# Will this change to a Trainium2 kernel pass its check?

The kernel runs 3 model parts in a row (ditl, mixerb, mamba370) on the 8 cores of one Trainium2 chip. It is written with Tile and Bass and kept as a source tree under src/, which a build step joins into one file. The check builds it, runs it in the instruction-level simulator with the race detector on, and compares the outputs with a reference. The source before the change passes.

## The change

~~~diff
--- a/src/ditl/attention.py
+++ b/src/ditl/attention.py
@@ -11,6 +11,7 @@
     sb, pe, act, dve = prog.sb, prog.pe, prog.act, prog.dve
     with prog.section("attention") as sec:
         a = Attention(prog, sec)
+        warm = lambda n: idle.keep_warm(prog, sec, S_BANKS[0], n)
         a.scores(0, 1, 2)
         v = [qkv.values(prog, sec, 0)]
         a.scores(3)
@@ -23,37 +24,34 @@
         a.exponentials(1)
         v.append(qkv.values(prog, sec, 3))
         a.ready = qkv.copy_values(prog, 1, v[3])
-        a.exped[2] = mod.rest(prog, sec, a.exped[2])
+        a.scores(4)
         a.values(0)
         a.values(1)
         a.scale("b")
+        a.exped[2] = mod.rest(prog, sec, a.exped[2])
+        a.turn("b")
+        a.scores(5)
         a.lent = own.turn(prog, sec, a.filled[1])
-        a.turn("b")
-        a.scores(4, 5, 6, 7)
+        a.scores(6, 7)
         a.rows(2)
+        warm(1)
+        a.rows(3, dve)
         a.exponentials(2)
-        a.rows(3, dve)
-        idle.keep_warm(prog, sec, S_BANKS[0], 1)
         a.exponentials(3)
+        warm(1)
+        a.values(2)
+        a.values(3)
+        a.scale("a")
+        a.turn("a")
         queries = [a.queries(g) for g in range(4)]
         sec.hold(pe, *queries, *prog.both("kz"), sb("val"), sb("ident"), sb("neg_max"), *prog.both("probT"), sb("mixed"))
         sec.hold(act, *queries, *prog.both("probT"), *prog.banks.pairs)
         sec.hold(dve, sb("stat2"), sb("neg_max"), sb("val"), sb("mixed"), sb("qz_a1"), *prog.banks.pairs)
-def attend_rest(prog):
-    sb = prog.sb
-    with prog.section("attention_a") as sec:
-        a = Attention(prog, sec)
-        a.values(2)
-        a.values(3)
-        a.scale("a")
-        a.turn("a")
-        sec.hold(prog.pe, sb("val"), sb("ident"), *prog.both("probT"), sb("mixed"))
-        sec.hold(prog.dve, sb("stat2"), sb("mixed"), prog.banks.pair(O_BANKS[0] // 2))
 class Attention:
     def __init__(self, prog, sec):
         self.prog, self.sec = prog, sec
         self.max, self.filled, self.exped, self.valued = {}, {}, {}, {}
-        self.ready, self.tiles = None, 0
+        self.tiles = 0
     def queries(self, group):
         return self.prog.sb(f"qz_{'ba'[group // 2]}{group % 2}")
     def scores(self, *units):
@@ -92,7 +90,7 @@
     def values(self, group):
         prog, nc, sb, pe, head = self.prog, self.prog.nc, self.prog.sb, self.prog.pe, group % 2
         prob = sb(f"probT_{head}")
-        pe.after(self.exped.get(2 * group + 1), self.ready)
+        pe.after(self.exped[2 * group + 1], self.ready, self.sent if group == 2 else None)
         for i in range(2):
             out = prog.banks.f32(O_BANKS[i])[:, head * 66 : head * 66 + 65]
             for kt in range(4):
@@ -113,5 +111,6 @@
         for i in range(2):
             inst = nc.tensor.transpose(out[:, i, :], sb("mixed")[:, i, :], sb("ident")[:])
         dve.after(pe.up(inst))
-        self.sec.free(dve.up(nc.vector.tensor_copy(dest[:].rearrange("p (b r) t -> p b (r t)", b=2), out)), dest)
+        self.sent = dve.up(nc.vector.tensor_copy(dest[:].rearrange("p (b r) t -> p b (r t)", b=2), out))
+        self.sec.free(self.sent, dest)
 
--- a/src/ditl/loads.py
+++ b/src/ditl/loads.py
@@ -23,7 +23,7 @@
     down = ins["ditl_w_down"]
     mats = [matrix(sb(n), m, run=1024) for n, m in (("w_o", ins["ditl_w_o"][:, :]), ("w_up", ins["ditl_w_up"][:, :]),
                                                     ("w_dn_0", down[0:256, :]), ("w_dn_1", down[256:512, :]))]
-    return [(mod, parts)] + mats
+    return [(mod, parts)] + mats[:2], mats[2:]
 def sliced(prog):
     sb, ins, pid = prog.sb, prog.ins, prog.rank["pool"]
     own = [(sb("xo")[32 * i : 32 * i + 32, :], ins["ditl_x"][bass.ds(pid * 32 + 256 * i, 32), :]) for i in range(2)]
--- a/src/ditl/plan.py
+++ b/src/ditl/plan.py
@@ -11,15 +11,14 @@
 def attend(prog):
     attention.attend(prog)
     prog.exchange.gather("mod_b", prog.sb("mod_mine_b"))
-    prog.exchange.scatter("mix_b", prog.sb("mixT_b"))
+    for half in "ba":
+        prog.exchange.scatter("mix_" + half, prog.sb("mixT_" + half))
     mod.add_rest(prog)
     own.biases(prog)
 def project(prog):
     exchange, sb = prog.exchange, prog.sb
     proj.first(prog)
     exchange.gather("h2_b", sb("h2_b"))
-    attention.attend_rest(prog)
-    exchange.scatter("mix_a", sb("mixT_a"))
     proj.second(prog)
     for name in ("root_b", "h2_a", "root_a"):
         exchange.gather(name, sb(name))
--- a/src/ditl/proj.py
+++ b/src/ditl/proj.py
@@ -20,9 +20,9 @@
 def second(prog):
     sb, pe, dve = prog.sb, prog.pe, prog.dve
     with prog.section("proj_a") as sec:
+        done = attend_out(prog, sec, "a")
         rooted = deviation(prog, sec, sb("root_b"), range(FT), EPS, SQUARE_BANK)
         fold.scale(prog, sec)
-        done = attend_out(prog, sec, "a")
         rounded = residual(prog, sec, "a", done)
         fold.bias(prog, sec)
         centered = center(prog, sec, sb("h2_a"), sb("x1h_a"), SUM_BANK, rounded)
--- a/src/schedule.py
+++ b/src/schedule.py
@@ -62,7 +62,7 @@
         exchange.settle("sp", ["w_in", "w_om", "cd1", "cu1", "td1", "vec_b"])
         mamba.finish(prog)
 def load_ditl(prog):
-    prog.stream.run("loads_ditl", ditl_loads.rest(prog), after=prog.sb("mod_all_a"))
+    prog.stream.run("loads_ditl", ditl_loads.rest(prog)[0], after=prog.sb("mod_all_a"))
 def load_own(prog):
     vec = prog.sb("vec_b")
     prog.read_rank("pool")
@@ -71,7 +71,7 @@
 def load_down(prog):
     vec = prog.sb("vec_b")
     vectors = vector_rows(vec, mixerb_loads.vectors(prog.ins)) + mamba_loads.vectors(prog, vec)
-    loads = [(vec, vectors)] + mixerb_loads.rows(prog) + mixerb_loads.block(prog, 0, run=1024)[0:3]
+    loads = ditl_loads.rest(prog)[1] + [(vec, vectors)] + mixerb_loads.rows(prog) + mixerb_loads.block(prog, 0, run=1024)[0:3]
     prog.stream.run("loads_down", loads, after=prog.sb("h2_all_b"))
 def load_later(prog):
     loads = mixerb_loads.block(prog, 0)[3:] + mamba_loads.heads(prog) + mixerb_loads.block(prog, 1)[0:3]
~~~

## Review

The change moves the second attention half into attend, splits the weight loads and reorders proj.second. This read of src/ditl/attention.py is to show which waits, banks and holds the attention code has before the change.

~~~text
$ cat -n src/ditl/attention.py | sed -n '1,80p'
1	from concourse import mybir
2	from src.common import idle
3	from src.ditl import mod, own, qkv
4	from src.ditl.config import HALF, ROW_AT
5	ALU, ACTF, BF16 = mybir.AluOpType, mybir.ActivationFunctionType, mybir.dt.bfloat16
6	X = mybir.AxisListType.X
7	UNITS = [(qt, head) for half in (1, 0) for head in (0, 1) for qt in (2 * half, 2 * half + 1)]
8	S_BANKS, ST_BANKS, O_BANKS = (0, 1, 2), (3, 4, 5), (6, 7)
9	TURN_AT = 512
10	def attend(prog):
11	    sb, pe, act, dve = prog.sb, prog.pe, prog.act, prog.dve
12	    with prog.section("attention") as sec:
13	        a = Attention(prog, sec)
14	        a.scores(0, 1, 2)
15	        v = [qkv.values(prog, sec, 0)]
16	        a.scores(3)
17	        a.rows(0)
18	        v.append(qkv.values(prog, sec, 1))
19	        a.exponentials(0)
20	        a.rows(1)
21	        v.append(qkv.values(prog, sec, 2))
22	        qkv.copy_values(prog, 0, v[1])
23	        a.exponentials(1)
24	        v.append(qkv.values(prog, sec, 3))
25	        a.ready = qkv.copy_values(prog, 1, v[3])
26	        a.exped[2] = mod.rest(prog, sec, a.exped[2])
27	        a.values(0)
28	        a.values(1)
29	        a.scale("b")
30	        a.lent = own.turn(prog, sec, a.filled[1])
31	        a.turn("b")
32	        a.scores(4, 5, 6, 7)
33	        a.rows(2)
34	        a.exponentials(2)
35	        a.rows(3, dve)
36	        idle.keep_warm(prog, sec, S_BANKS[0], 1)
37	        a.exponentials(3)
38	        queries = [a.queries(g) for g in range(4)]
39	        sec.hold(pe, *queries, *prog.both("kz"), sb("val"), sb("ident"), sb("neg_max"), *prog.both("probT"), sb("mixed"))
40	        sec.hold(act, *queries, *prog.both("probT"), *prog.banks.pairs)
41	        sec.hold(dve, sb("stat2"), sb("neg_max"), sb("val"), sb("mixed"), sb("qz_a1"), *prog.banks.pairs)
42	def attend_rest(prog):
43	    sb = prog.sb
44	    with prog.section("attention_a") as sec:
45	        a = Attention(prog, sec)
46	        a.values(2)
47	        a.values(3)
48	        a.scale("a")
49	        a.turn("a")
50	        sec.hold(prog.pe, sb("val"), sb("ident"), *prog.both("probT"), sb("mixed"))
51	        sec.hold(prog.dve, sb("stat2"), sb("mixed"), prog.banks.pair(O_BANKS[0] // 2))
52	class Attention:
53	    def __init__(self, prog, sec):
54	        self.prog, self.sec = prog, sec
55	        self.max, self.filled, self.exped, self.valued = {}, {}, {}, {}
56	        self.ready, self.tiles = None, 0
57	    def queries(self, group):
58	        return self.prog.sb(f"qz_{'ba'[group // 2]}{group % 2}")
59	    def scores(self, *units):
60	        prog, nc, sb, pe, dve = self.prog, self.prog.nc, self.prog.sb, self.prog.pe, self.prog.dve
61	        for u in units:
62	            (qt, head), out = UNITS[u], prog.banks.f32(S_BANKS[u % 3])
63	            pe.after(self.max.get(u - 3), self.filled.get((u - 3) // 2), self.lent if u == 6 else None)
64	            m = pe.up(nc.tensor.matmul(out, self.queries(u // 2)[:, qt % 2 * 128 : (qt % 2 + 1) * 128], sb(f"kz_{head}")[:], start=True, stop=True))
65	            dve.after(m)
66	            self.max[u] = dve.up(nc.vector.tensor_reduce(sb("neg_max")[:, u : u + 1], out, X, ALU.max, negate=True))
67	    def rows(self, group, lane=None):
68	        prog, nc, sb, pe, lane = self.prog, self.prog.nc, self.prog.sb, self.prog.pe, lane or self.prog.act
69	        at, bank = ROW_AT[group % 2], prog.banks.f32(S_BANKS[(2 * group + 1) % 3])
70	        pe.after(self.max[2 * group + 1])
71	        for i in range(2):
72	            u = 2 * group + i
73	            inst = nc.tensor.matmul(bank[at : at + 1, i * 128 : (i + 1) * 128], sb("neg_max")[:, u : u + 1], sb("ident")[:], start=True, stop=True)
74	        lane.after(pe.up(inst))
75	        dst, src = self.queries(group)[at : at + 1, :], bank[at : at + 1, 0:HALF]
76	        self.filled[group] = lane.up(nc.scalar.copy(dst, src) if lane is prog.act else nc.vector.tensor_copy(dst, src))
77	    def exponentials(self, group):
78	        prog, nc, sb, pe, act, head = self.prog, self.prog.nc, self.prog.sb, self.prog.pe, self.prog.act, group % 2
79	        prob = sb(f"probT_{head}")
80	        pe.after(self.filled[group])
~~~

Lines 26 to 37 gave the old order, and lines 8 and 63 the banks and score waits; they did not show how exped and prob are filled or what turn does. What do exponentials, values, scale and turn read, write and wait on?

~~~text
$ cat -n src/ditl/attention.py | sed -n '77,125p'
77	    def exponentials(self, group):
78	        prog, nc, sb, pe, act, head = self.prog, self.prog.nc, self.prog.sb, self.prog.pe, self.prog.act, group % 2
79	        prob = sb(f"probT_{head}")
80	        pe.after(self.filled[group])
81	        for pair in range(2):
82	            n = self.tiles
83	            self.tiles += 1
84	            out = prog.banks.f32(ST_BANKS[n % 3])
85	            pe.after(self.exped.get(n - 3))
86	            for i in range(2):
87	                kt = 2 * pair + i
88	                inst = nc.tensor.matmul(out[:, i * HALF : (i + 1) * HALF], sb(f"kz_{head}")[:, kt * 128 : (kt + 1) * 128], self.queries(group)[:],
89	                                        start=True, stop=True)
90	            act.after(pe.up(inst), self.valued.get(group - 2))
91	            self.exped[n] = act.up(nc.scalar.activation(prob[:, 2 * pair : 2 * pair + 2, :].rearrange("p k q -> p (k q)"), out, ACTF.Exp))
92	    def values(self, group):
93	        prog, nc, sb, pe, head = self.prog, self.prog.nc, self.prog.sb, self.prog.pe, group % 2
94	        prob = sb(f"probT_{head}")
95	        pe.after(self.exped.get(2 * group + 1), self.ready)
96	        for i in range(2):
97	            out = prog.banks.f32(O_BANKS[i])[:, head * 66 : head * 66 + 65]
98	            for kt in range(4):
99	                inst = nc.tensor.matmul(out, prob[:, kt, i * 128 : (i + 1) * 128], sb("val")[:, kt, head, 0:65], start=kt == 0, stop=kt == 3)
100	        self.valued[group] = pe.up(inst)
101	    def scale(self, half):
102	        prog, nc, sb, dve = self.prog, self.prog.nc, self.prog.sb, self.prog.dve
103	        out = prog.banks.wide(O_BANKS[0] // 2, 132).rearrange("p b (h e) -> p b h e", h=2)
104	        inv = sb("stat2")[:].rearrange("p (b h) -> p b h", b=2)
105	        dve.after(self.valued[1 if half == "b" else 3])
106	        dve.after(dve.up(nc.vector.reciprocal(inv, out[:, :, :, 64])))
107	        self.scaled = dve.up(nc.vector.tensor_tensor(sb("mixed")[:].rearrange("p b (h e) -> p b h e", h=2), out[:, :, :, 0:64],
108	                                                     inv.unsqueeze(3).to_broadcast([128, 2, 2, 64]), ALU.mult))
109	    def turn(self, half):
110	        prog, nc, sb, pe, dve = self.prog, self.prog.nc, self.prog.sb, self.prog.pe, self.prog.dve
111	        dest, out = sb("mixT_" + half), prog.banks.pair(O_BANKS[0] // 2)[:].bitcast(BF16).rearrange("p (b c) -> p b c", b=2)[:, :, TURN_AT : TURN_AT + 128]
112	        pe.after(self.scaled)
113	        for i in range(2):
114	            inst = nc.tensor.transpose(out[:, i, :], sb("mixed")[:, i, :], sb("ident")[:])
115	        dve.after(pe.up(inst))
116	        self.sec.free(dve.up(nc.vector.tensor_copy(dest[:].rearrange("p (b r) t -> p b (r t)", b=2), out)), dest)
~~~

What does mod.rest wait on, and which banks and tiles does it use?

~~~text
$ cat -n src/ditl/mod.py | sed -n '1,80p'
1	from concourse import mybir
2	from src.common import idle
3	ALU, X = mybir.AluOpType, mybir.AxisListType.X
4	BANK, COND_BANK = 6, 4
5	REST_BANK = 5
6	FIRST = {"a": 0, "b": 16}
7	def project(prog, sec):
8	    nc, sb, pe, act = prog.nc, prog.sb, prog.pe, prog.act
9	    w, cond, mine, ps = sb("w_mod_a"), sb("cond"), sb("mod_mine_a"), prog.banks.f32(BANK)
10	    idle.table(prog, "silu")
11	    row, col = sb("cond_in"), prog.banks.f32(COND_BANK)[:, 0:1]
12	    m = pe.up(nc.tensor.matmul(col, row[:], sb("ones_row")[0:1, 0:1], start=True, stop=True))
13	    sec.free(m, row, sb("ones_row"))
14	    act.after(m)
15	    m = act.up(nc.scalar.activation(cond[:], col, mybir.ActivationFunctionType.Silu))
16	    sec.free(m, prog.banks.pair(COND_BANK // 2))
17	    pe.after(m)
18	    for g in range(mine.shape[1]):
19	        inst = nc.tensor.matmul(ps[:, g : g + 1], w[:, g * 128 : (g + 1) * 128], cond[:], start=True, stop=True)
20	    m = pe.up(inst)
21	    sec.free(m, w, cond)
22	    act.after(m)
23	    m = act.up(nc.scalar.copy(mine[:], ps[:, 0 : mine.shape[1]]))
24	    sec.free(m, mine, prog.banks.pair(BANK // 2))
25	    idle.table(prog, "exp")
26	def rest(prog, sec, free):
27	    nc, sb = prog.nc, prog.sb
28	    prog.pe.after(free)
29	    w, cond, mine, ps = sb("w_mod_b"), sb("cond"), sb("mod_mine_b"), prog.banks.f32(REST_BANK)
30	    for g in range(mine.shape[1]):
31	        inst = nc.tensor.matmul(ps[:, g : g + 1], w[:, g * 128 : (g + 1) * 128], cond[:], start=True, stop=True)
32	    m = prog.pe.up(inst)
33	    sec.free(m, w, cond)
34	    prog.act.after(m)
35	    m = prog.act.up(nc.scalar.copy(mine[:], ps[:, 0 : mine.shape[1]]))
36	    sec.free(m, mine)
37	    return m
38	def add_up(prog, sec, part):
39	    nc, sb, dve = prog.nc, prog.sb, prog.dve
40	    every, first = sb("mod_all_" + part), FIRST[part]
41	    out = sb("mod")[:, first : first + every.shape[2]]
42	    dve.after(dve.up(nc.vector.tensor_reduce(out, every[:].rearrange("p r g -> p g r"), X, ALU.add)))
43	    m = dve.up(nc.vector.tensor_tensor(out, out, sb("col_m")[:, first : first + every.shape[2]], ALU.add))
44	    sec.free(m, every, sb("col_m"), sb("mod"))
45	    return m
46	def first(prog):
47	    with prog.section("mod_a") as sec:
48	        project(prog, sec)
49	def add_rest(prog):
50	    with prog.section("mod_sum") as sec:
51	        add_up(prog, sec, "b")
52	def add_ones(prog):
53	    nc, col, pool = prog.nc, prog.sb("col_m"), prog.pool
54	    with prog.section("mod_ones") as sec:
55	        for c in (1, 4):
56	            m = pool.up(nc.gpsimd.tensor_scalar(col[:, 8 * c : 8 * c + 8], col[:, 8 * c : 8 * c + 8], 1.0, None, ALU.add))
57	        sec.free(m, col)
58	def view(prog):
59	    return prog.sb("mod")[:].rearrange("p (c t) -> p c t", c=6)
~~~

The attention code borrows a value named lent from own.turn. Which bank does own.turn use, and what does it wait on?

~~~text
$ cat -n src/ditl/own.py | sed -n '1,80p'
1	from concourse import mybir
2	from src.ditl.mod import view
3	from src.ditl.config import B_DN, FT, GATE2, SHIFT2
4	ALU = mybir.AluOpType
5	BANK = 0
6	def turn(prog, sec, free):
7	    nc, sb, pe, act = prog.nc, prog.sb, prog.pe, prog.act
8	    xo, xoT, bank = sb("xo"), sb("xoT"), prog.banks.b16(BANK)
9	    pe.after(free)
10	    for ft in range(FT):
11	        inst = nc.tensor.transpose(bank[:, ft * 64 : (ft + 1) * 64], xo[:, ft * 128 : (ft + 1) * 128], sb("ident")[0:64, 0:64])
12	    m = pe.up(inst)
13	    sec.free(m, xo)
14	    act.after(m)
15	    copied = act.up(nc.scalar.copy(xoT[:].rearrange("p f t -> p (f t)"), bank[:, 0:512]))
16	    sec.free(copied, xoT)
17	    return copied
18	def biases(prog):
19	    nc, sb, pool = prog.nc, prog.sb, prog.pool
20	    mod, col, gated = view(prog), sb("col_a"), sb("gated")
21	    with prog.section("own_biases") as sec:
22	        nc.gpsimd.tensor_copy(sb("shift2")[:], mod[:, SHIFT2, :])
23	        m = pool.up(nc.gpsimd.tensor_tensor(gated[:], mod[:, GATE2, :], col[:, B_DN : B_DN + 8], ALU.mult))
24	        sec.free(m, sb("mod"), col, gated, sb("shift2"))
~~~

exponentials uses banks 3 to 5, values and turn use 6 and 7, mod.rest uses 5, and own.turn uses bank 0 after filled[1]. Hazards to settle: warm(1) in bank 0 right after rows(2), where PE has waited max[5] but maybe not max[6] of scores(6); a values(2) overwrite of banks 6 and 7; probT reuse; mod.rest in bank 5 later; the stream split and its semaphore counts. What does keep_warm write, and does it wait for anything before it writes bank 0?

~~~text
$ cat -n src/common/idle.py | sed -n '1,60p'
1	SETS = {"silu": "silu_and_others", "exp": "natural_log_exp_and_others", "gelu": "gelu_apprx_tanh_and_others"}
2	def table(prog, name):
3	    prog.nc.scalar.preload_act_table_set(SETS[name])
4	def keep_warm(prog, sec, bank, n):
5	    for _ in range(n):
6	        inst = prog.nc.tensor.matmul(prog.banks.f32(bank), prog.sb("zeros")[:, 0:128], prog.sb("zeros")[:], start=True, stop=True)
7	    sec.free(prog.pe.up(inst), prog.sb("zeros"), prog.banks.pair(bank // 2))
~~~

The meaning of after and up decides whether max[6] is covered. Where are the engine lanes, sections, holds and frees defined?

~~~text
$ grep -rnE 'def (after|up|free|hold|section|run|settle|scatter|gather)\b' src
src/ditl/ffn.py:11:def up(prog, half):
src/mixerb/channel_mix.py:6:def run(prog, sec, block, mixed):
src/mixerb/channel_mix.py:11:    def up(m):
src/schedule.py:14:def run(tc, ins, outs):
src/common/stream.py:13:    def run(self, name, loads, queue="sp", after=None):
src/common/lanes.py:6:    def up(self, inst):
src/common/lanes.py:10:    def after(self, *marks):
src/common/lanes.py:23:    def free(self, mark, *tensors):
src/common/lanes.py:25:    def hold(self, lane, *tensors):
src/common/exchange.py:25:    def gather(self, name, mine):
src/common/exchange.py:28:    def scatter(self, name, mine):
src/common/exchange.py:37:    def settle(self, queue, loaded):
src/common/program.py:20:    def section(self, name):
src/mamba370/plan.py:7:def run(prog):
~~~

keep_warm at src/common/idle.py lines 4 to 7 writes the whole named bank and adds no wait, so only earlier PE waits can protect scores unit 6 in bank 0. How do lanes count marks, and does after on max[5] cover max[6]?

~~~text
$ cat -n src/common/lanes.py | sed -n '1,60p'
1	ENGINES = ("pe", "act", "dve", "pool")
2	class Lane:
3	    def __init__(self, tc, name, engine):
4	        self.name, self.eng, self.n = name, engine, 0
5	        self.sem = tc.alloc_semaphore("lane_" + name)
6	    def up(self, inst):
7	        inst.then_inc(self.sem, 1)
8	        self.n += 1
9	        return (self, self.n)
10	    def after(self, *marks):
11	        for m in marks:
12	            if m is not None:
13	                self.eng.wait_ge(m[0].sem, m[1])
14	class Section:
15	    def __init__(self, prog, name):
16	        self.prog, self.name, self.done, self.held = prog, name, {}, []
17	    def __enter__(self):
18	        for lane in self.prog.lanes:
19	            lane.n = 0
20	        self.guard = self.prog.tc.tile_critical(name=self.name, done=self.done)
21	        self.guard.__enter__()
22	        return self
23	    def free(self, mark, *tensors):
24	        self.done.setdefault((mark[0].sem, mark[1]), []).extend(t[:] for t in tensors)
25	    def hold(self, lane, *tensors):
26	        self.held.append((lane, tensors))
27	    def loaded(self, sem, count, *tensors):
28	        self.done.setdefault((sem, count), []).extend(t[:] for t in tensors)
29	    def __exit__(self, kind, value, trace):
30	        if kind is None:
31	            for lane, tensors in [h for h in self.held if h[0].n]:
32	                self.free((lane, lane.n), *tensors)
33	            for lane in self.prog.lanes:
34	                if lane.n:
35	                    self.done.setdefault((lane.sem, lane.n), [])
36	        return self.guard.__exit__(kind, value, trace)
37	def make_lanes(tc):
38	    nc = tc.nc
39	    return [Lane(tc, n, e) for n, e in zip(ENGINES, (nc.tensor, nc.scalar, nc.vector, nc.gpsimd))]
~~~

Lane marks are plain counts per lane, wait_ge is issued exactly as asked (lanes.py lines 10 to 13), so max[5] does not cover max[6]. The split of the weight loads goes through the stream. How does the stream place loads, semaphores and waits?

~~~text
$ cat -n src/common/stream.py | sed -n '1,70p'
1	RING = {"sp": 5, "act": 4, "pool": 3}
2	class Queue:
3	    def __init__(self, tc, name, engine):
4	        self.engine = engine
5	        self.sems = [tc.alloc_semaphore(f"stream_{name}{i}") for i in range(RING[name])]
6	        self.paced = tc.alloc_semaphore(f"paced_{name}")
7	        self.issued, self.landed = 0, [0] * RING[name]
8	class Stream:
9	    def __init__(self, prog):
10	        self.prog = prog
11	        tc, nc = prog.tc, prog.nc
12	        self.queues = {n: Queue(tc, n, e) for n, e in (("sp", nc.sync), ("act", nc.scalar), ("pool", nc.gpsimd))}
13	    def run(self, name, loads, queue="sp", after=None):
14	        q, done = self.queues[queue], {}
15	        start = list(q.landed)
16	        with self.prog.tc.tile_critical(name=name, done=done):
17	            if after is not None:
18	                q.engine.keepalive_nop([q.engine.lower_ap(after[:])]).then_inc(q.paced, 1)
19	                done[(q.paced, 1)] = [after[:]]
20	            for tensor, pieces in loads:
21	                i = q.issued % len(q.sems)
22	                if q.landed[i] > start[i]:
23	                    q.engine.wait_ge(q.sems[i], q.landed[i] - start[i])
24	                for dst, src in pieces:
25	                    q.engine.dma_start(dst, src).then_inc(q.sems[i], 16)
26	                    q.landed[i] += 16
27	                done.setdefault((q.sems[i], q.landed[i] - start[i]), []).append(tensor[:])
28	                q.issued += 1
~~~

The schedule fixes when attend, project and the loads are issued. In which order do they run?

~~~text
$ cat -n src/schedule.py | sed -n '1,80p'
1	from src.common import consts, idle
2	from src.common.loading import vector_rows
3	from src.common.program import Program
4	from src.ditl import ffn, finish, qkv
5	from src.ditl import loads as ditl_loads
6	from src.ditl import plan as ditl
7	from src.mamba370 import loads as mamba_loads
8	from src.mamba370 import plan as mamba
9	from src.mamba370 import setup as mamba_setup
10	from src.mixerb import fold, gains
11	from src.mixerb import loads as mixerb_loads
12	from src.mixerb import plan as mixer
13	from src.mixerb import sums as mixer_sums
14	def run(tc, ins, outs):
15	    prog = Program(tc, ins, outs)
16	    with tc.manual_schedule(), prog.exchange.open() as handle:
17	        prog.exchange.attach(handle)
18	        sb, exchange = prog.sb, prog.exchange
19	        prog.stream.run("loads_vectors", ditl_loads.vectors(prog), "act")
20	        prog.stream.run("loads_first", ditl_loads.first(prog))
21	        consts.first(prog)
22	        qkv.frame(prog)
23	        ditl.modulate(prog)
24	        load_own(prog)
25	        load_ditl(prog)
26	        ditl.begin(prog)
27	        ditl.attend(prog)
28	        ditl.project(prog)
29	        consts.later(prog)
30	        load_down(prog)
31	        ditl.feed_forward(prog)
32	        exchange.let_pass("y0_all_b")
33	        exchange.gather("y0_rest", sb("y0_b")[:, 6:8, :])
34	        load_later(prog)
35	        gains.spread(prog, 0)
36	        fold.scale(prog, 0)
37	        fold.add_up(prog, 0)
38	        mixer.mix(prog, 0, sb("y0_all_b"))
39	        mamba_setup.diagonals(prog)
40	        ffn.down(prog, "a", 0)
41	        gains.spread(prog, 1)
42	        mixer.add(prog, 0, "x2", sb("y0_b")[:, 0:6, :], sb("x2_own"))
43	        load_last(prog)
44	        fold.scale(prog, 1)
45	        ffn.down(prog, "a", 1)
46	        fold.add_up(prog, 1)
47	        exchange.let_pass("x2_all")
48	        exchange.scatter_parts("part_a")
49	        mixer.mix(prog, 1, sb("x2_all"))
50	        idle.table(prog, "exp")
51	        mamba_setup.fold_gain(prog)
52	        finish.finish(prog, "a")
53	        mixer.add(prog, 1, "y1", sb("x2_own")[:], sb("y1"))
54	        mamba.share_stats(prog)
55	        exchange.let_pass("y1_all")
56	        exchange.gather("y0_a", sb("y0_a"))
57	        mamba_setup.join(prog)
58	        finish.store(prog, "b")
59	        mamba.run(prog)
60	        mixer_sums.store(prog)
61	        finish.store(prog, "a")
62	        exchange.settle("sp", ["w_in", "w_om", "cd1", "cu1", "td1", "vec_b"])
63	        mamba.finish(prog)
64	def load_ditl(prog):
65	    prog.stream.run("loads_ditl", ditl_loads.rest(prog), after=prog.sb("mod_all_a"))
66	def load_own(prog):
67	    vec = prog.sb("vec_b")
68	    prog.read_rank("pool")
69	    loads = ditl_loads.sliced(prog) + [(vec, mamba_loads.own_taps(prog, vec))] + mixerb_loads.own(prog)
70	    prog.stream.run("loads_own", loads, "pool")
71	def load_down(prog):
72	    vec = prog.sb("vec_b")
73	    vectors = vector_rows(vec, mixerb_loads.vectors(prog.ins)) + mamba_loads.vectors(prog, vec)
74	    loads = [(vec, vectors)] + mixerb_loads.rows(prog) + mixerb_loads.block(prog, 0, run=1024)[0:3]
75	    prog.stream.run("loads_down", loads, after=prog.sb("h2_all_b"))
76	def load_later(prog):
77	    loads = mixerb_loads.block(prog, 0)[3:] + mamba_loads.heads(prog) + mixerb_loads.block(prog, 1)[0:3]
78	    prog.stream.run("loads_later", loads, after=prog.sb("y0_all_b"))
79	def load_last(prog):
80	    prog.read_rank("sp")
~~~

Lines read so far show no wait on max[6] before the new warm(1). The race detector decides whether an unordered PE write and DVE read of bank 0 is reported. Where in lib is the race detector?

~~~text
$ grep -rnE 'race_detect|RaceDetect|data race|[Dd]etect.* race|happens.before' lib/concourse
(library or docs, not printed)
~~~

The grep pointed to lib/concourse/race_detector.pyi lines 2 to 241 and bass_interp.py. warm(1) and score unit 6 write and read the same bank 0. What does the detector check?

~~~text
$ cat -n lib/concourse/race_detector.pyi | sed -n '1,80p'
(library or docs, not printed)
~~~

Whether the feed-forward can wait for the late w_dn load is still open after schedule.py lines 30 and 31. Where does ffn.py read w_dn?

~~~text
$ cat -n src/ditl/ffn.py | sed -n '1,70p'
1	from concourse import mybir
2	from src.common import idle
3	from src.common.mlp import down_parts, rows_of, up_gelu
4	from src.common.elementwise import along
5	from src.ditl.config import FT, OWN
6	ALU = mybir.AluOpType
7	UP_BANKS, DOWN = (0, 1, 2, 3), ((4, (0, 1)), (5, (2, 3)), (6, (4, 5)), (7, (6, 7)))
8	def both(prog, half):
9	    with prog.section("ffn_" + half) as sec:
10	        _down(prog, sec, half, _up(prog, sec, half))
11	def up(prog, half):
12	    with prog.section("ffn_up_" + half) as sec:
13	        _up(prog, sec, half)
14	def down(prog, half, step):
15	    with prog.section(f"ffn_down_{half}{step}") as sec:
16	        _down(prog, sec, half, None, DOWN[2 * step : 2 * step + 2])
17	def _up(prog, sec, half):
18	    sb, h2, hid, root = prog.sb, prog.sb("h2_all_" + half), prog.sb("hid_" + half), prog.sb("root_all_" + half)
19	    idle.table(prog, "gelu")
20	    made = up_gelu(prog, sec, sb("w_up2"), [h2[:, :, ft, :] for ft in range(FT)], hid, sb("b_up")[:], UP_BANKS,
21	                   scale=(root[:].rearrange("p r t -> p (r t)"), sb("pre")))
22	    sec.hold(prog.act, hid, sb("b_up"), sb("pre"))
23	    sec.hold(prog.dve, root, sb("pre"))
24	    sec.hold(prog.pe, h2)
25	    return made
26	def _down(prog, sec, half, made, groups=DOWN):
27	    nc, sb, pool = prog.nc, prog.sb, prog.pool
28	    hid, x1 = sb("hid_" + half), sb("x1_" + half)
29	    w = prog.both("w_dn")
30	    down_parts(prog, sec, rows_of(w[0]) + rows_of(w[1]), hid, prog.both("part_" + half), made, groups)
31	    sec.hold(prog.pe, *w)
32	    if groups[-1] == DOWN[-1]:
33	        m = pool.up(nc.gpsimd.tensor_tensor(x1[:], x1[:], along(sb("gated")[:], OWN), ALU.add))
34	        sec.free(m, x1, sb("gated"))
~~~

race_detector.pyi lines 44 to 49 name a report, PsumBankConflict, for unordered accesses by two engines to the same 32-partition quadrant of a PSUM bank; a read counts too. ffn.py lines 29 to 31 read the down weights in the sections schedule.py issues after load_down, so the split load opens no gap there. Does the check report the unordered access to bank 0 by the first warm(1)?

## Verdict

1. The change issues warm(1) in bank 0 between rows(2) and rows(3, dve), moves the second half into attend, splits the loads and reorders proj.second.
2. Score unit 6 uses bank 0 (attention.py 62); DVE reads it in max[6] (66). Before, keep_warm followed rows(3), which waits on max[7] (70), later on DVE than max[6].
3. Now PE has waited on max[4] for unit 7 (63; filled[2] is not set) and on max[5] in rows(2). lanes.py 10-13 waits for exactly that count. keep_warm (idle.py 4-7) adds no wait and writes the whole of bank 0. PE write and DVE read are unordered: the hazard fires.
4. values(2) waits on sent, after scale and turn read banks 6 and 7, and values(3) follows it on PE: closed. probT is guarded by valued (90), bank 5 by exped[2] from mod.rest (37, 85), own.turn in bank 0 by filled[1] and lent (63).
5. ffn.py 29-31 reads w_dn after load_down (schedule.py 30, 31); stream.py 15-27 counts from each start.
6. Step 3 weighs most: a data race on PSUM bank 0.

Forecast: data race.

## The check

~~~text
tile_stack_ditl_mixerb_mamba370.py: 49 modules, 1919 lines
E   concourse.bass_interp.WorkerRaceCondition: Worker process crashed during simulation: 1 (exit code 1), 2 (exit code 1), 3 (exit code 1), 4 (exit code 1), 5 (exit code 1), 6 (exit code 1), 7 (exit code 1), 8 (exit code 1)
E   Worker 1 raised bass_rust.PsumBankConflict: PSUM bank conflict (core 0): DVE READ(pair0) and the earlier PE WRITE(pair0) both use PSUM bank 0, partitions 0-31, and nothing orders them: the earlier instruction is PE instruction #195 and engine DVE is only synchronized with PE instructions through #191. Two engines may not access one 2048-byte PSUM bank within the same 32-partition quadrant at the same time, reads included and whether or not their bytes overlap (here partitions 0-127 on PE and 0-127 on DVE): the bank is one single-ported RAM per partition and the hardware does not arbitrate. On trn2 the NEFF runs to completion and NRT reports TRAINIUM_NC_ERROR_TYPE_PSUM_COLLISION (NRT_EXEC_COMPLETED_WITH_ERR, code 1004), a colliding read can return corrupted data and a colliding Activation or DVE write is mostly dropped; measured for every pairing of a PE write, an Activation read or write and a DVE read or write in one block, clean across quadrants and across banks. Order the two with a semaphore wait, or put them on different banks. (neuron-cc's scheduler fences such pairs, in a 
E   Prior Instruction I-771 :  PE Matmult out=[dt.float32@pair0_set:[[1024, 128], [1, 512]]] in=[dt.bfloat16@timed_kernel/zeros_95_set:[[512, 128], [1, 512]], dt.bfloat16@timed_kernel/zeros_95_set:[[512, 128], [1, 128]]] start_tensor_calc=True stop_tensor_calc=True tile_size=(128, 128) tile_position=(0, 0)  update:S[lane_pe]++1 layer=timed_kernel
E   Current Instruction I-761 : DVE TensorReduce wait:S[lane_pe]>=31 out=[dt.bfloat16@timed_kernel/neg_max_129_set+6:[[8, 128], [1, 1]]] in=[dt.float32@pair0_set:[[1024, 128], [1, 512]]] op=AluOpType.max axis=AxisListType.X negate=True  update:S[lane_dve]++1 layer=timed_kernel
E   Prior WRITE AP: PhysicalAccessPattern(ap=[[1024, 128], [1, 512]], offset=0, dtype=dt.float32, dynamic_ap_info=None, memref='pair0', memsetref='pair0_set', shape_register=None, bass_ap=None)
E   Current READ AP: PhysicalAccessPattern(ap=[[1024, 128], [1, 512]], offset=0, dtype=dt.float32, dynamic_ap_info=None, memref='pair0', memsetref='pair0_set', shape_register=None, bass_ap=None)
E   Prior Instruction Traceback:
E     File "test_sim_stack_ditl_mixerb_mamba370.py", line 1161, in test_tile_stack_ditl_mixerb_mamba370
E       _rtest()
E     File "test_sim_stack_ditl_mixerb_mamba370.py", line 867, in test_tile_stack_ditl_mixerb_mamba370
E       _ret = tile_stack_ditl_mixerb_mamba370_kernel(tc, ins, outs)
E     File "src/main.py:8, in tile_stack_ditl_mixerb_mamba370_kernel
E       schedule__run(tc, ins, outs)
E     File "src/schedule.py:27, in schedule__run
E       ditl_plan__attend(prog)
E     File "src/ditl/plan.py:12, in ditl_plan__attend
E       ditl_attention__attend(prog)
E     File "src/ditl/attention.py:37, in ditl_attention__attend
E       warm(1)
E     File "src/ditl/attention.py:14, in <lambda>
E       warm = lambda n: common_idle__keep_warm(prog, sec, ditl_attention__S_BANKS[0], n)
E     File "src/common/idle.py:6, in common_idle__keep_warm
E       inst = prog.nc.tensor.matmul(prog.banks.f32(bank), prog.sb("zeros")[:, 0:128], prog.sb("zeros")[:], start=True, stop=True)
E   Current Instruction Traceback:
E     File "test_sim_stack_ditl_mixerb_mamba370.py", line 1161, in test_tile_stack_ditl_mixerb_mamba370
E       _rtest()
E     File "test_sim_stack_ditl_mixerb_mamba370.py", line 867, in test_tile_stack_ditl_mixerb_mamba370
E       _ret = tile_stack_ditl_mixerb_mamba370_kernel(tc, ins, outs)
E     File "src/main.py:8, in tile_stack_ditl_mixerb_mamba370_kernel
E       schedule__run(tc, ins, outs)
E     File "src/schedule.py:27, in schedule__run
E       ditl_plan__attend(prog)
E     File "src/ditl/plan.py:12, in ditl_plan__attend
E       ditl_attention__attend(prog)
E     File "src/ditl/attention.py:35, in ditl_attention__attend
E       a.scores(6, 7)
E     File "src/ditl/attention.py:64, in scores
E       self.max[u] = dve.up(nc.vector.tensor_reduce(sb("neg_max")[:, u : u + 1], out, ditl_attention__X, ditl_attention__ALU.max, negate=True))
E   (The other workers' errors are in this exception's `raised`, and on stderr.)
1 failed
~~~

## Finding the cause

The check answered that bank 0 is the conflict: PE instruction #195 from warm(1) at attention.py line 37 against the DVE reduce from scores(6, 7) at line 35. Every score reduce up to unit 6 is a lane_dve mark kept in a.max, so can a PE wait on a.max[6] before the first warm(1) order the two and let the whole check pass?

The PsumBankConflict names PSUM bank 0: the earlier PE write is the zeros matmul of keep_warm (idle.py line 6), issued by the first warm(1) at attention.py line 37; the DVE read is the reduce of scores(6, 7), line 64 of the changed file, with output column neg_max+6, which is unit 6. Unit 6 goes to S_BANKS[0]. Before warm(1), PE waited on max[4] for unit 7 and on max[5] in rows(2), so nothing made it wait for max[6]; keep_warm adds no wait. The old order put keep_warm after rows(3, dve), whose wait on max[7] also covered max[6]. The change moved a warm(1) ahead of rows(3, dve), and PE overwrote the scores of unit 6 before DVE had read them.

~~~diff
--- a/src/ditl/attention.py
+++ b/src/ditl/attention.py
@@ -34,6 +34,7 @@
         a.lent = own.turn(prog, sec, a.filled[1])
         a.scores(6, 7)
         a.rows(2)
+        pe.after(a.max[6])
         warm(1)
         a.rows(3, dve)
         a.exponentials(2)
~~~

The check likely passes. PE waits for the reduce of unit 6 before the first warm(1), and that reduce depends on PE work already issued, so the wait closes no cycle. The second warm(1) follows the wait on max[7], and no further conflict was found in the lines read.

~~~text
tile_stack_ditl_mixerb_mamba370.py: 49 modules, 1920 lines
Relative error of output 0 in the simulator: 2.399e-03
Relative error of output 1 in the simulator: 4.913e-03
Relative error of output 2 in the simulator: 6.450e-03
1 passed
~~~

## Why

The first warm(1) in src/ditl/attention.py stood between rows(2) and rows(3, dve). Through keep_warm it writes the whole of PSUM bank 0, in pair0, and adds no wait. DVE reads unit 6's scores from that bank in the reduce marked max[6], but PE had waited on lane_dve only up to max[5]. The check raised PsumBankConflict for that PE matmul and that DVE reduce. With pe.after(a.max[6]) put before the first warm(1) and the rest of the change kept, the check passed, which isolates the missing wait.

Carry away: after unit 6's scores in attend, keep_warm on bank 0 held where PE had first waited for unit 6's reduce, through max[7] in rows(3) before the change and through max[6] itself in the version that passed, and failed where PE had waited only to max[5].

Read before the verdict: src/ditl/attention.py:1-80, src/ditl/attention.py:77-125, src/ditl/mod.py:1-80, src/ditl/own.py:1-80, src/common/idle.py:1-60, src/common/lanes.py:1-60, src/common/stream.py:1-70, src/schedule.py:1-80, lib/concourse/race_detector.pyi:1-80, src/ditl/ffn.py:1-70.
